# Will this change to a Trainium2 kernel pass its check?

The kernel runs 3 model parts in a row (opt350, modernb, gemma1b) on the 8 cores of one Trainium2 chip. It is written with Tile and Bass and kept as a source tree under src/, which a build step joins into one file. The check builds it, runs it in the instruction-level simulator with the race detector on, and compares the outputs with a reference. The source before the change passes.

## The change

~~~diff
--- a/src/common/consts.py
+++ b/src/common/consts.py
@@ -1,63 +1,68 @@
 import numpy as np
 from concourse import bass
 from src.common.base import ALU, BF16, F32, MASKED, P
+from src.common.lanes import FREE
 class Consts:
     def __init__(self, ctx):
-        self.nc, self.arena = ctx.nc.real, ctx.arena
-        self.ident = self._ident()
+        self.ctx, self.nc, self.arena = ctx, ctx.nc.real, ctx.arena
+        self.ident = self.make("ident", [P, P], [[-1, P]])
+        self.causal = self.arena("causal")
+        self.nc.gpsimd.memset(self.causal[:], 0.0)
+        self.select(self.causal[:], [[-1, P]], 0, 1, ALU.is_ge, MASKED)
         self.ones = self.arena.small.tile([P, P], BF16, name="ones", bufs=1)
         self.nc.gpsimd.memset(self.ones[:], 1.0)
+        self.row_pick = self.make("row_pick", [6, 6, 64], [[-1, 6], [0, 64]])
+    def select(self, ap, pattern, base, mult, op, fill):
+        self.nc.gpsimd.affine_select(out=ap, in_=ap, pattern=pattern, compare_op=op, fill=fill, base=base, channel_multiplier=mult)
+    def make(self, name, shape, pattern, base=0, mult=1):
+        t = self.arena.small.tile(list(shape), BF16, name=name, bufs=1)
+        self.nc.gpsimd.memset(t[:], 0.0)
+        self.select(t[:], pattern, base, mult, ALU.not_equal, 1.0)
+        return t
     def core_number(self):
-        self.pid = self.nc.gpsimd.partition_id()
+        self.pid = self.nc.sync.partition_id()
         table = self.nc.inline_tensor(np.arange(8, dtype=np.float32).reshape(8, 1), name="core_numbers")
         self.core = self.arena.small.tile([P, 1], F32, name="core", bufs=1)
-        self.nc.gpsimd.dma_start(out=self.core[:], in_=table[bass.ds(self.pid, 1), :].to_broadcast([P, 1]))
-    def masks(self):
-        self.half_pick, self.half_mask = self.half_select(), self.half_causal()
-        self.group = self.group_sum()
-        self.row_pick = self._tile("row_pick", [6, 6, 64])
-        self._select(self.row_pick[:], [[-1, 6], [0, 64]], 0, 1, ALU.not_equal, 1.0)
-        self.same32 = self.combine("same32", 32, [0.25] * 4)
-        self.same64 = self.combine("same64", 64, [0.5] * 2)
-    def _tile(self, name, shape, value=0.0, dtype=BF16):
-        t = self.arena.small.tile(list(shape), dtype, name=name, bufs=1)
-        self.nc.gpsimd.memset(t[:], value)
-        return t
-    def _select(self, ap, pattern, base, mult, op, fill):
-        self.nc.gpsimd.affine_select(out=ap, in_=ap, pattern=pattern, compare_op=op, fill=fill, base=base, channel_multiplier=mult)
-    def _ident(self):
-        t = self._tile("ident", [P, P])
-        self._select(t[:], [[-1, P]], 0, 1, ALU.not_equal, 1.0)
-        return t
-    def half_select(self):
-        t = self.arena("half_pick")
-        self.nc.gpsimd.memset(t[:], 0.0)
+        self.nc.sync.dma_start(out=self.core[:], in_=table[bass.ds(self.pid, 1), :].to_broadcast([P, 1]))
+    def products(self):
+        nc, A, ident = self.ctx.nc, self.arena, self.ident
+        rep = {}
+        for m in (16, 32, 64):
+            t = rep[m] = A(f"rep{m}")
+            nc.vector.tensor_copy(out=t[:].rearrange("r (k q) -> r k q", q=m), in_=ident[:m, :m].unsqueeze(1).to_broadcast([m, P // m, m]))
+        yield FREE
+        pat = A.bank([P, 2, P])
+        for i, m in enumerate((32, 64)):
+            nc.tensor.matmul(out=pat[:, i], lhsT=rep[m][:], rhs=rep[m][:], start=True, stop=True)
+        one = A.bank([P, 16 + 64])
+        nc.tensor.matmul(out=one[:, :16], lhsT=rep[16][:], rhs=ident[:16, :16], start=True, stop=True)
+        nc.tensor.matmul(out=one[:, 16:], lhsT=rep[64][:], rhs=ident[:64, :64], start=True, stop=True)
+        yield FREE
+        pick, fold = A("half_pick"), A("fold64")
+        nc.vector.memset(pick[:], 0.0)
         for b in range(2):
-            for half in range(2):
-                self._select(t[:, b, 64 * b : 64 * b + 64], [[-1, 64]], -64 * half, 1, ALU.not_equal, 1.0)
-        return t
-    def half_causal(self):
-        whole, t = self.arena("causal"), self.arena("half_causal")
-        self.nc.gpsimd.memset(whole[:], 0.0)
-        self._select(whole[:], [[-1, P]], 0, 1, ALU.is_ge, MASKED)
+            nc.vector.tensor_copy(out=pick[:, b, 64 * b : 64 * b + 64], in_=one[:, 16:])
+        nc.scalar.copy(out=fold[:], in_=pat[:, 1])
+        yield FREE
+        ps = A.bank([P, 2, P])
         for b in range(2):
-            for half in range(2):
-                self.nc.vector.tensor_copy(out=t[64 * half : 64 * half + 64, b], in_=whole[64 * b : 64 * b + 64])
-        return t
-    def group_sum(self):
-        one = self._tile("group_one", [P, 16])
-        for k in range(8):
-            self._select(one[:], [[-1, 16]], -16 * k, 1, ALU.not_equal, 1.0)
-        t = self._tile("group_sum", [P, 4, 64])
+            half = slice(64 * b, 64 * b + 64)
+            nc.tensor.matmul(out=ps[:, b], lhsT=fold[half], rhs=self.causal[half], start=True, stop=True)
+        yield FREE
+        self.half_pick, self.half_mask = pick, A("half_causal")
+        nc.scalar.copy(out=self.half_mask[:], in_=ps[:])
+        self.same32, self.same64 = self.combine("same32", pat[:, 0], 32, [0.25] * 4), self.combine("same64", pat[:, 1], 64, [0.5] * 2)
+        self.third32 = self.combine("third32", pat[:, 0], 32, [1 / 3, 1 / 3, 1 / 3, 0.0])
+        self.third64 = self.combine("third64", pat[:, 1], 64, [2 / 3, 1 / 3])
+        self.group = A.small.tile([P, 4, 64], BF16, name="group", bufs=1)
+        nc.vector.memset(self.group[:], 0.0)
         for g in range(4):
-            self.nc.vector.tensor_copy(out=t[:, g, 16 * g : 16 * g + 16], in_=one[:])
-        return t
-    def combine(self, name, m, weights):
-        t = self._tile(name, [P, P], dtype=F32)
-        for k in range(1 - P // m, P // m):
-            self._select(t[:], [[-1, P]], m * k, 1, ALU.not_equal, 1.0)
-        for j, w in enumerate(weights):
-            part = t[m * j : m * (j + 1)]
-            self.nc.vector.tensor_scalar(out=part, in0=part, scalar1=w, scalar2=None, op0=ALU.mult)
+            nc.vector.tensor_copy(out=self.group[:, g, 16 * g : 16 * g + 16], in_=one[:, :16])
+        yield FREE
+    def combine(self, name, pattern, m, weights):
+        t = self.arena.small.tile([P, P], F32, name=name, bufs=1)
+        for j, w in enumerate(weights if len(set(weights)) > 1 else weights[:1]):
+            part = slice(m * j, m * (j + 1)) if len(set(weights)) > 1 else slice(0, P)
+            self.ctx.nc.vector.tensor_scalar(out=t[part], in0=pattern[part], scalar1=w, scalar2=None, op0=ALU.mult)
         return t
 
--- a/src/gemma1b/load.py
+++ b/src/gemma1b/load.py
@@ -29,6 +29,8 @@
     for i, name in enumerate(GAINS):
         nc.scalar.dma_start(out=A("g_gain_rows")[i : i + 1], in_=row(name))
     ctx.g = small = {}
+    index = small["index"] = A.small.tile([P, SEQ, 4], F32, name="g_index", bufs=1)
+    nc.real.gpsimd.iota(index[:], pattern=[[-1, SEQ], [-32, 4]], base=0, channel_multiplier=1, allow_small_or_imprecise_dtypes=True)
     for name, src in (("g_qn", row("g_qn")), ("g_kn", row("g_kn")), ("cos", ins["gemma1b_cos"][:, :]), ("sin", ins["gemma1b_sin"][:, :])):
         width = src.shape[1]
         small[name] = A.small.tile([P, width], BF16, name=f"g_{name}", bufs=1)
@@ -42,7 +44,7 @@
             nc.tensor.matmul(out=ps[32 * j : 32 * j + 32, :width], lhsT=ctx.consts.row_pick[:4, i, :32], rhs=raw[:, at : at + width], start=True, stop=True, tile_position=(0, 32 * j))
         banks.append(ps)
         small[name] = A.small.tile([P, WIDE], F32, name=f"g_{name}", bufs=1)
-        nc.real.gpsimd.memset(small[name][:], 0.0)
+        nc.vector.memset(small[name][:, 256:], 0.0)
         yield FREE
     for name, ps in zip(GAINS, banks):
         for rows, cols in ((slice(0, 128), slice(0, 256)), (slice(0, 32), slice(256, 384))):
@@ -50,10 +52,8 @@
         yield FREE
     twice = A.work("g_twice", [P, 1], F32)
     nc.vector.tensor_scalar(out=twice[:], in0=ctx.consts.core[:], scalar1=2.0, scalar2=None, op0=ALU.mult)
-    index = A.small.tile([P, SEQ, 4], F32, name="g_index", bufs=1)
-    nc.real.gpsimd.iota(index[:], pattern=[[-1, SEQ], [-32, 4]], base=0, channel_multiplier=1, allow_small_or_imprecise_dtypes=True)
     own = small["own"] = A.small.tile([P, SEQ, 4], BF16, name="g_own", bufs=1)
-    nc.vector.tensor_scalar(out=own[:], in0=index[:], scalar1=twice[:], scalar2=None, op0=ALU.is_equal)
+    nc.vector.tensor_scalar(out=own[:], in0=small["index"][:], scalar1=twice[:], scalar2=None, op0=ALU.is_equal)
     yield
 def transpose_keys(ctx):
     yield ctx.stream.need("g_k")
--- a/src/modernb/plan.py
+++ b/src/modernb/plan.py
@@ -22,9 +22,9 @@
     Buf("m_pt", (128, 3, 3, 96), BF16, "m_attn1", "m_attn1"),
     Buf("m_raw0", (32, 2, 32), BF16, "o_load", "o_qkv1"),
     Buf("m_raw1", (32, 2, 32), BF16, "o_load", "o_qkv1"),
-    Buf("m_gap0", (32, T), F32, "o_qkv0", "o_qkv0"),
-    Buf("m_gap1", (32, T), F32, "o_qkv0", "o_qkv0"),
-    Buf("m_gapf", (32, 4, FAST_KEYS), F32, "o_qkv0", "o_qkv0"),
+    Buf("m_gap0", (32, T), F32, "o_load", "o_qkv1"),
+    Buf("m_gap1", (32, T), F32, "o_load", "o_qkv1"),
+    Buf("m_gapf", (32, 4, FAST_KEYS), F32, "o_load", "o_qkv1"),
     Buf("m_qf", (64, HH * 3, 32), BF16, "m_attnf", "m_attnf"),
     Buf("m_pf", (96, HH, FAST_KEYS), BF16, "m_attnf", "m_attnf"),
     Buf("m_ef", (96, HH, FAST_KEYS), BF16, "m_attnf", "m_attnf"),
--- a/src/modernb/tables.py
+++ b/src/modernb/tables.py
@@ -3,13 +3,13 @@
 from src.common.lanes import FREE
 from src.modernb.config import FAST_KEYS, REACH, SETS
 def load_rope(ctx):
-    pool = ctx.nc.real.gpsimd
+    nc = ctx.nc.real
     for s in SETS[:2]:
         first, raw = 0 if s.block == 0 else 128, ctx.arena(f"m_raw{s.name}")
-        pool.memset(raw[:], 0.0)
+        nc.gpsimd.memset(raw[:], 0.0)
         for n, name in enumerate(("cos", "sin")):
             src = ctx.ins[f"modernb_{name}"][first : first + 8 * s.own, :].rearrange("(s t) c -> s t c", s=8)
-            pool.dma_start(out=raw[: s.own, n], in_=src[bass.ds(ctx.consts.pid, 1)].rearrange("o t c -> (o t) c"))
+            nc.sync.dma_start(out=raw[: s.own, n], in_=src[bass.ds(ctx.consts.pid, 1)].rearrange("o t c -> (o t) c"))
 def rope(ctx, s):
     nc, A, raw = ctx.nc, ctx.arena, ctx.arena(f"m_raw{s.name}")
     ps = A.bank([96, 2, 32])
@@ -26,43 +26,34 @@
     nc.vector.tensor_tensor(out=gap[:], in0=gap[:], in1=gap[:], op=ALU.mult)
     nc.vector.tensor_scalar(out=t[:], in0=gap[:], scalar1=float(REACH**2), scalar2=MASKED, op0=ALU.is_gt, op1=ALU.mult)
     return t
-def window(ctx, s):
-    nc, A = ctx.nc, ctx.arena
-    gap = A("m_gap" + s.name)
-    first, step = (0, 16.0) if s.block == 0 else (128, 32.0)
-    iota = lambda ap, pattern, base: nc.gpsimd.iota(ap, pattern=pattern, base=base, channel_multiplier=1, allow_small_or_imprecise_dtypes=True)
-    iota(gap[:, :128], [[-1, 128]], first)
-    for h in range(2):
-        iota(gap[:, 128 * (h + 1) : 128 * (h + 2)], [[-32, 8], [-1, 16]], first - 128 - 16 * h)
-    here = A.work("m_here", [32, 1], F32)
-    nc.vector.tensor_scalar(out=here[:], in0=ctx.consts.core[:32], scalar1=step, scalar2=None, op0=ALU.mult)
-    nc.vector.tensor_scalar(out=gap[:], in0=gap[:], scalar1=here[:], scalar2=None, op0=ALU.add)
-    return windowed(ctx, f"m_window{s.name}", gap)
-def fast_window(ctx):
-    gap = ctx.arena("m_gapf")
-    ctx.nc.gpsimd.iota(gap[:], pattern=[[0, 4], [-1, FAST_KEYS]], base=1, channel_multiplier=2, allow_small_or_imprecise_dtypes=True)
-    return windowed(ctx, "m_windowf", gap)
+def gaps(ctx):
+    iota = lambda ap, pattern, base, mult=1: ctx.nc.real.gpsimd.iota(ap, pattern=pattern, base=base, channel_multiplier=mult, allow_small_or_imprecise_dtypes=True)
+    for s in SETS[:2]:
+        gap, first = ctx.arena("m_gap" + s.name), 0 if s.block == 0 else 128
+        iota(gap[:, :128], [[-1, 128]], first)
+        for h in range(2):
+            iota(gap[:, 128 * (h + 1) : 128 * (h + 2)], [[-32, 8], [-1, 16]], first - 128 - 16 * h)
+    iota(ctx.arena("m_gapf")[:], [[0, 4], [-1, FAST_KEYS]], 1, 2)
 def picks(ctx):
-    out = {}
+    ctx.m["pick"] = out = {}
     for name, m, ranges, cols, step in (("0", 32, 3, 32, 2), ("1", 64, 2, 32, 2), ("fast", 32, 3, 8, 4)):
-        t = ctx.consts._tile(f"m_pick{name}", [P, ranges, cols])
+        t = ctx.arena.small.tile([P, ranges, cols], BF16, name=f"m_pick{name}", bufs=1)
         used = min(cols, m // step)
-        ctx.consts._select(t[:, :, :used], [[-m, ranges], [-step, used]], 1 - step, 1, ALU.not_equal, 1.0)
+        ctx.nc.real.gpsimd.memset(t[:], 0.0)
+        ctx.consts.select(t[:, :, :used], [[-m, ranges], [-step, used]], 1 - step, 1, ALU.not_equal, 1.0)
         out[name] = t
-    return out
-def ropes(ctx):
-    ctx.m["rope"] = {}
+def tables(ctx):
+    nc, m = ctx.nc, ctx.m
+    m["rope"], m["window"] = {}, {}
     for s in SETS[:2]:
-        ctx.m["rope"][s.name] = rope(ctx, s)
+        m["rope"][s.name] = rope(ctx, s)
         yield FREE
-def tables(ctx):
-    m = ctx.m
-    m["window"] = {}
-    for s in SETS[:2]:
-        m["window"][s.name] = window(ctx, s)
+        gap, here = ctx.arena("m_gap" + s.name), ctx.arena.work("m_here", [32, 1], F32)
+        nc.vector.tensor_scalar(out=here[:], in0=ctx.consts.core[:32], scalar1=float(s.own), scalar2=None, op0=ALU.mult)
+        nc.vector.tensor_scalar(out=gap[:], in0=gap[:], scalar1=here[:], scalar2=None, op0=ALU.add)
+        m["window"][s.name] = windowed(ctx, f"m_window{s.name}", gap)
         yield FREE
-    m["window"]["f"] = fast_window(ctx)
-    m["pick"] = picks(ctx)
-    m["combine"] = {"0": ctx.consts.combine("m_same0", 32, [1 / 3, 1 / 3, 1 / 3, 0.0]), "1": ctx.consts.combine("m_same1", 64, [2 / 3, 1 / 3])}
-    yield
+    m["window"]["f"] = windowed(ctx, "m_windowf", ctx.arena("m_gapf"))
+    m["combine"] = {"0": ctx.consts.third32, "1": ctx.consts.third64}
+    yield FREE
 
--- a/src/opt350/load.py
+++ b/src/opt350/load.py
@@ -27,7 +27,7 @@
     x = ctx.ins["opt350_x"][b.cols, :].rearrange("(s t) (j c) -> s j t c", s=8, j=rows.ranges)
     for j in range(rows.ranges):
         src = x[bass.ds(ctx.consts.pid, 1), j].rearrange("o t c -> (o t) c")
-        nc.gpsimd.dma_start(out=ctx.arena(f"o_xown{b.i}")[rows.part(j)], in_=src)
+        nc.sync.dma_start(out=ctx.arena(f"o_xown{b.i}")[rows.part(j)], in_=src)
 def load_weights(ctx):
     A, ins, load = ctx.arena, ctx.ins, ctx.stream.load
     load("o_wo", matrix(A("o_wo")[:], ins["opt350_w_o"][:, :]))
--- a/src/opt350/plan.py
+++ b/src/opt350/plan.py
@@ -7,7 +7,9 @@
     "opt350_w_up": (None, EIGHT), "opt350_b_up": (EIGHT,), "opt350_w_down": (EIGHT, None),
 }
 BUFS = [
-    Buf("causal", (128, 128), BF16, "o_load", "o_load"),
+    Buf("causal", (128, 128), BF16, "o_load", "o_qkv0"),
+    *(Buf(f"rep{m}", (m, 128), BF16, "o_qkv0", "o_qkv0") for m in (16, 32, 64)),
+    Buf("fold64", (128, 128), BF16, "o_qkv0", "o_qkv0"),
     Buf("half_pick", (128, 2, 128), BF16, "o_load", "o_attn1b"),
     Buf("half_causal", (128, 2, 128), BF16, "o_load", "o_attn1b"),
     Buf("vector_rows", (34, 128), BF16, "o_load", "o_qkv0"),
--- a/src/schedule.py
+++ b/src/schedule.py
@@ -26,7 +26,7 @@
 PHASES = [
     ("o_load", "", ""),
     ("", "", "o_qkv0 o_attn0"),
-    ("m_load_a", "o_mix0 o_proj0 o_gather0", "o_qkv1"),
+    ("m_load_a", "o_mix0 gains o_proj0 o_gather0", "o_qkv1 tables"),
     ("m_load_f", "o_ffn0", "o_attn1"),
     ("g_load_k", "o_sum0 m_norm0 m_qkv0 m_keys0", "o_attn1b o_mix1 o_proj1 o_gather1"),
     ("g_load_w", "m_attnf m_projf m_ffnf g_in", "o_ffn1"),
@@ -39,9 +39,11 @@
 PHASE_OF = {name: i for i, row in enumerate(PHASES) for names in row for name in names.split()}
 def stages(ctx):
     return {
-        "o_qkv0": lambda: [qkv.transpose_x(ctx, B0), turn_columns(ctx), m_tables.tables(ctx), qkv.qkv(ctx, B0)],
-        "o_attn0": lambda: [attention.attend(ctx, B0.tiles), load.early_gains(ctx), m_tables.ropes(ctx), g_load.constants(ctx)],
+        "o_qkv0": lambda: [ctx.consts.products(), qkv.transpose_x(ctx, B0), turn_columns(ctx), qkv.qkv(ctx, B0)],
+        "o_attn0": lambda: [attention.attend(ctx, B0.tiles)],
         "o_mix0": lambda: [proj.exchange_mix(ctx, B0)],
+        "gains": lambda: [load.early_gains(ctx)],
+        "tables": lambda: [m_tables.tables(ctx), g_load.constants(ctx)],
         "o_qkv1": lambda: [qkv.transpose_x(ctx, B1), qkv.qkv(ctx, B1)],
         "o_proj0": lambda: [proj.project(ctx, B0)],
         "o_gather0": lambda: [proj.gather_x1(ctx, B0)],
@@ -101,11 +103,12 @@
     load.load_rows(ctx)
     g_load.load_vectors(ctx)
     load.load_weights(ctx)
-    ctx.consts.masks()
     ctx.consts.core_number()
     for b in BLOCKS:
         load.load_own(ctx, b)
     m_tables.load_rope(ctx)
+    m_tables.picks(ctx)
+    m_tables.gaps(ctx)
 def turn_columns(ctx):
     ctx.columns.turn()
     yield FREE
~~~

## Review

The change moves constants, tables and the gains into other stages. Which files make up src/ and where could placement and phases be defined?

~~~text
$ wc -l src/*
    1 src/NAME
  206 src/build.py
   89 src/common/arena.py
   12 src/common/base.py
   62 src/common/consts.py
    8 src/common/exchange.py
   19 src/common/gelu.py
   90 src/common/lanes.py
    6 src/common/norms.py
   16 src/common/pe.py
   28 src/common/stream.py
   51 src/common/tiled.py
   20 src/common/vectors.py
   87 src/gemma1b/attention.py
   13 src/gemma1b/config.py
   66 src/gemma1b/ffn.py
   24 src/gemma1b/finish.py
   72 src/gemma1b/load.py
   42 src/gemma1b/plan.py
   86 src/gemma1b/qkv.py
   42 src/gemma1b/tiled.py
    9 src/main.py
   89 src/modernb/attention.py
   17 src/modernb/config.py
   56 src/modernb/ffn.py
   12 src/modernb/finish.py
   23 src/modernb/keys.py
   12 src/modernb/load.py
   52 src/modernb/plan.py
   64 src/modernb/qkv.py
   67 src/modernb/tables.py
   69 src/opt350/attention.py
   18 src/opt350/config.py
   34 src/opt350/ffn.py
   32 src/opt350/finish.py
   45 src/opt350/load.py
   51 src/opt350/plan.py
   44 src/opt350/proj.py
   35 src/opt350/qkv.py
  126 src/schedule.py
 1895 total
~~~

The list shows arena.py, lanes.py, stream.py and schedule.py, which are likely the ones that decide memory and order. How do work and bank in arena.py pick their slots in lines 79-89?

~~~text
$ cat -n src/common/arena.py | sed -n '76,89p'
76	        n = self.turns[name] = self.turns.get(name, -1) + 1
77	        t = self(name)
78	        return t[:, n % t.shape[1]]
79	    def work(self, name, shape, dtype, bufs=2):
80	        name = f"{name}_{self.lane}"
81	        return self.small.tile(list(shape), dtype, name=name, tag=name, bufs=bufs)
82	    def const(self, value):
83	        if value not in self.consts:
84	            t = self.consts[value] = self.small.tile([128, 1], F32, name=f"const{len(self.consts)}", bufs=1)
85	            self.tc.nc.gpsimd.memset(t[:], value)
86	        return self.consts[value]
87	    def bank(self, shape, dtype=F32, tag=None):
88	        tag = "fast" if self.lane == "fast" else tag or "main"
89	        return self.banks.tile(list(shape), dtype, name=tag, tag=tag, bufs={"fast": 3, "main": 4}.get(tag, 1))
~~~

arena.bank (87-89) gives tag main four slots and fast three. Hazards: PSUM reuse of pat and one, arena phases. What do lanes.py 81-90 order?

~~~text
$ cat -n src/common/lanes.py | sed -n '78,90p'
78	            now = busy["tensor"]
79	            late = [lane for lane in open_ if self.ready[lane] > now + 0.3]
80	            pick = open_[0] if len(open_) == 1 or not late else min(open_, key=lambda lane: self.ready[lane]) if len(late) == 2 else next(x for x in open_ if x not in late)
81	            self.step(pick, todo[pick])
82	def ordered(tc):
83	    E = mybir.EngineType
84	    return tc.manual_schedule(engines={E.PE, E.Activation, E.DVE})
85	def skewed(n, *stages):
86	    for r in range(n + len(stages) - 1):
87	        for i in reversed(range(len(stages))):
88	            if 0 <= r - i < n:
89	                stages[i](r - i)
90	                yield FREE
~~~

What does schedule.py do in 80-126, and in which order do load, constants and phases run?

~~~text
$ cat -n src/schedule.py | sed -n '80,126p'
80	        "m_ffn1": lambda: [m_ffn.ffn(ctx, SET1)],
81	        "m_out": lambda: [m_finish.publish(ctx, SET0), m_finish.publish(ctx, SET1)],
82	    }
83	def loads(ctx):
84	    return {
85	        "o_load": lambda: first_loads(ctx),
86	        "m_load_a": lambda: m_load.load_attn(ctx),
87	        "m_load_f": lambda: m_load.load_ffn(ctx),
88	        "g_load_k": lambda: g_load.load_keys(ctx, "k"),
89	        "g_load_w": lambda: g_load.load_qkv(ctx),
90	        "g_load_v": lambda: g_load.load_keys(ctx, "v"),
91	        "g_load_o": lambda: g_load.load_o(ctx),
92	        "g_load_u": lambda: g_load.load_up(ctx),
93	        "g_load_d": lambda: g_load.load_down(ctx),
94	    }
95	def first_loads(ctx):
96	    ctx.consts = Consts(ctx)
97	    load.load_x(ctx)
98	    ctx.nc.scalar.preload_act_table_set("natural_log_exp_and_others")
99	    ctx.columns = Columns(ctx, [f"opt350_{n}" for n in load.COLUMNS] + [f"modernb_{n}" for n in m_load.COLUMNS])
100	    load.load_rest_of_x(ctx)
101	    load.load_rows(ctx)
102	    g_load.load_vectors(ctx)
103	    load.load_weights(ctx)
104	    ctx.consts.masks()
105	    ctx.consts.core_number()
106	    for b in BLOCKS:
107	        load.load_own(ctx, b)
108	    m_tables.load_rope(ctx)
109	def turn_columns(ctx):
110	    ctx.columns.turn()
111	    yield FREE
112	def run(tc, ins, outs, stack):
113	    arena = Arena(tc, opt_plan.BUFS + m_plan.BUFS + g_plan.BUFS, PHASE_OF)
114	    arena.open(stack)
115	    ctx = SimpleNamespace(tc=tc, nc=Meter(tc.nc), ins=ins, outs=outs, arena=arena, m={})
116	    ctx.stream, lanes = Stream(ctx), Lanes(ctx)
117	    make, fetch = stages(ctx), loads(ctx)
118	    with ordered(tc):
119	        for phase, (load_, fast, main) in enumerate(PHASES):
120	            arena.now, arena.lane = phase, "main"
121	            for name in load_.split():
122	                fetch[name]()
123	            lanes.run([(n, whole(make[n])) for n in fast.split()], [(n, whole(make[n])) for n in main.split()])
124	def whole(make):
125	    for gen in make():
126	        yield from gen
~~~

lanes.py 82-84 lists PE, Activation and DVE for manual_schedule. What do docs/ say about it, and about offsets and done sections?

~~~text
$ grep -rnE 'tile_critical|shared_outs|manual_schedule|offset=|done=' docs
(library or docs, not printed)
~~~

The grep in docs/ pointed to 02-tile.md lines 48-89 and 118-200, on offsets, peers' writes and done sections. What orders a shared slot?

~~~text
$ cat -n docs/trainium-docs/programming-models/02-tile.md | sed -n '46,112p'
(library or docs, not printed)
~~~

The same page in docs/ was pointed to at lines 135-194 by that grep. What does the page leave to the kernel to order?

~~~text
$ cat -n docs/trainium-docs/programming-models/02-tile.md | sed -n '133,206p'
(library or docs, not printed)
~~~

Line 171 of the docs page names, among what Tile leaves unordered in ordinary code too, one PSUM bank written by matmuls of different row tiles; ps takes fold rows 0-63 and 64-127. What do docs/ say of row tiles and banks?

~~~text
$ grep -rnE 'row.tile|row tiles|row.group|same (PSUM )?bank|concurrent.*matmul|tile_position' docs/trainium-docs
(library or docs, not printed)
~~~

The library counts beside docs/, since the simulator decides. Where does lib/concourse infer tile_position from operand partitions or check row tiles in one bank?

~~~text
$ grep -rnE 'row.tile|row_tile|row.group.*bank|bank.*row.group|tile_position( is|=None|:).*|infer.*tile_position' lib/concourse
(library or docs, not printed)
~~~

The grep named race_detector.pyi line 47 on row tiles. When does that detector report two row tiles in a bank?

~~~text
$ cat -n lib/concourse/race_detector.pyi | sed -n '25,90p'
(library or docs, not printed)
~~~

The grep in docs/ named 01-tensor-engine.md line 433, where row tiles are told to use a bank of their own. What conditions stand there, about lines 425-440, on row position, size and ordering?

~~~text
$ cat -n docs/trainium-docs/engines/01-tensor-engine.md | sed -n '426,442p'
(library or docs, not printed)
~~~

Line 433 of the engine page and the docstring treat two row tiles writing the same quadrant of one bank, with no order between them, as a conflict; by line 431 the row position follows from where lhsT and rhs start in SBUF. Does existing code in src anywhere write one bank from two row tiles, and with what ordering?

~~~text
$ grep -rnE 'tensor\.matmul\(|nop\(|drain|accumulate\(' src
src/opt350/attention.py:13:        nc.tensor.matmul(out=s[:], lhsT=qT[rows, i * 128 : n], rhs=kT[rows, lo : lo + width], start=True, stop=not last)
src/opt350/attention.py:16:                nc.tensor.matmul(out=s[:, width - 128 :], lhsT=pick[rows, b], rhs=mask[rows, b], start=False, stop=b == 1)
src/opt350/attention.py:55:        accumulate(nc, mix[i][:, h], [(pt[u][:, j], v[:, j, h * HD : (h + 1) * HD]) for j in range(i + 1)])
src/opt350/qkv.py:32:        accumulate(nc, ps[:, i - first], pairs)
src/gemma1b/tiled.py:11:    nc.tensor.matmul(out=ps[:], lhsT=ctx.consts.same32[:], rhs=part[:], start=True, stop=True)
src/gemma1b/tiled.py:37:            ctx.nc.tensor.matmul(out=out, lhsT=lhsT, rhs=rhs, start=i == 0, stop=i == n - 1, tile_position=(0, 32 * j))
src/gemma1b/finish.py:14:    accumulate(nc, z[:], [(ctx.consts.ident[:], parts[:, r]) for r in range(8)])
src/gemma1b/attention.py:23:                    nc.tensor.matmul(out=out[rows, :w], lhsT=qT[:, c, b], rhs=rhs, start=c == 0, stop=c == 1, tile_position=(0, rows.start))
src/gemma1b/attention.py:73:            nc.tensor.matmul(out=out[rows], lhsT=lhsT, rhs=rhs, start=i == 0, stop=i == CH, tile_position=(0, 32 * b))
src/gemma1b/ffn.py:45:                nc.tensor.matmul(out=ps[32 * j : 32 * j + 32, n], lhsT=hT[:, k], rhs=w[:, k, n, j * FT : (j + 1) * FT], start=k == 0, stop=k == KC - 1, tile_position=(0, 32 * j))
src/gemma1b/load.py:42:            nc.tensor.matmul(out=ps[32 * j : 32 * j + 32, :width], lhsT=ctx.consts.row_pick[:4, i, :32], rhs=raw[:, at : at + width], start=True, stop=True, tile_position=(0, 32 * j))
src/gemma1b/qkv.py:15:            nc.tensor.matmul(out=out, lhsT=ident[:96, 32 * src : 32 * src + 32], rhs=y[:, col : col + n], start=done == 0, stop=done + n == width, tile_position=(0, 32 * j))
src/gemma1b/qkv.py:55:                nc.tensor.matmul(out=ps[32 * j : 32 * j + 32], lhsT=hT[:, k], rhs=w[:, k, first + j], start=k == 0, stop=k == KC - 1, tile_position=(0, 32 * j))
src/gemma1b/qkv.py:75:        nc.tensor.matmul(out=ps[:, c], lhsT=q[:, c * 128 : (c + 1) * 128], rhs=own[:], start=True, stop=True)
src/gemma1b/qkv.py:79:        nc.tensor.matmul(out=ps[:, c], lhsT=kv[:32, c * 128 : (c + 1) * 128], rhs=own[:32, :, 0], start=True, stop=True)
src/gemma1b/qkv.py:83:        nc.tensor.matmul(out=ps[:, b], lhsT=own[32:64, b, 1:2], rhs=kv[32:64], start=True, stop=True)
src/modernb/tables.py:17:        nc.tensor.matmul(out=ps[32 * j : 32 * j + 32], lhsT=ctx.consts.ident[:32, :32], rhs=raw[:], start=True, stop=True, tile_position=(0, 32 * j))
src/modernb/attention.py:11:            ctx.nc.tensor.matmul(out=mix[rows, head // 2], lhsT=lhsT, rhs=rhs, start=c == 0, stop=c == chunks - 1, tile_position=(0, rows.start))
src/modernb/attention.py:23:            nc.tensor.matmul(out=sc[rows], lhsT=ident[:32, :32], rhs=ctx.m["window"][s.name][:], start=True, stop=False, tile_position=(0, 32 * j))
src/modernb/attention.py:27:                nc.tensor.matmul(out=sc[rows, 128 * c : 128 * c + 128], lhsT=qT[:, h, rows], rhs=k, start=False, stop=c == 2, tile_position=(0, 32 * j))
src/modernb/attention.py:64:        nc.tensor.matmul(out=sc[rows], lhsT=ident[:32, :32], rhs=ctx.m["window"]["f"][:], start=True, stop=False, tile_position=(0, 32 * j))
src/modernb/attention.py:67:            nc.tensor.matmul(out=sc[rows, h], lhsT=qf[:, 3 * h + j], rhs=both[:, 1, h, j, :6], start=False, stop=h == HH - 1, tile_position=(0, 32 * j))
src/modernb/keys.py:9:            nc.tensor.matmul(out=ps[:, j - lo], lhsT=pick[:, j], rhs=y[:], start=True, stop=True)
src/common/tiled.py:19:            nc.tensor.matmul(out=out[rows.part(j)], lhsT=lhsT, rhs=rhs, start=first and i == 0, stop=last and i == n - 1, tile_position=(0, rows.m * j), skip_group_check=resume)
src/common/tiled.py:35:    nc.tensor.matmul(out=ps[:], lhsT=combine[:n], rhs=mv[:n], start=True, stop=True)
src/common/pe.py:8:def accumulate(nc, out, pairs, first=True, last=True):
src/common/pe.py:11:        nc.tensor.matmul(out=out, lhsT=lhsT, rhs=rhs, start=first and i == 0, stop=last and i == n - 1)
src/common/pe.py:15:        accumulate(nc, out, some, i == 0, i + at_once >= len(pairs))
~~~

The src grep showed no nop or drain, and attention.py 13-16 keeps pick and mask on the same rows as qT. Remaining question for the check: does the detector report the two halves written into ps?

## Verdict

1. The change builds half_causal on the tensor engine. ps = A.bank([P, 2, P]) takes 2*128*4 = 1024 bytes per partition, in one bank. Matmul b=0 reads fold[0:64] and causal[0:64], matmul b=1 reads rows 64-127; both write partitions 0-127 of ps.
2. Before: half_causal wrote this mask with vector copies (consts.py), without PSUM.
3. Now: the start partitions give row tiles at 0 and 64 (engine page, line 431). Line 171 of the Tile page leaves it to the kernel to order matmuls of different row tiles that write one bank; src/ has no nop or drain. PsumBankConflict (race_detector.pyi 44-49) names this case. attention.py 13-16 avoids it: pick and mask use the same rows as qT. This risk weighs most and likely fires. pat and one start at row 0.
4. PSUM slots: pat, one and ps are three of four main slots (arena.py 89); whole (schedule.py 124) runs generators one by one. Closed.
5. Phases: m_raw and m_gap end at o_qkv1, phase 2, where tables now runs. Closed.
6. Reused bytes: for tiles placed by offset, line 48 of the Tile page has the first write held until earlier tiles on those bytes are done with. Closed on documentation.

Forecast: data race.

## The check

~~~text
tile_stack_opt350_modernb_gemma1b.py: 38 modules, 1729 lines
E   concourse.bass_interp.WorkerRaceCondition: Worker process crashed during simulation: 2 (exit code 1), 3 (exit code 1), 4 (exit code 1), 5 (exit code 1), 6 (exit code 1), 7 (exit code 1), 8 (exit code 1)
E   Worker 2 raised bass_rust.PsumBankConflict: PSUM bank conflict (core 1): PE WRITE(main_288) and the earlier PE WRITE(main_288) both use PSUM bank 2, partitions 0-31, and nothing orders them: the earlier instruction is PE instruction #10 and engine PE is only synchronized with PE instructions through #4. PSUM collision: two Tensor Engine matmuls from different row tiles (stationary operands at SBUF partitions 0 and 64, tiling mode 64x128) write the same PSUM bank quadrant (partitions 0-127 and 0-127) without ordering. The PE array runs different row tiles of one tiling mode concurrently; on trn2 this is NRT error 1004 (PSUM_COLLISION) at 4 or more fp32 columns per matmul and silently wrong sums at 1-2 columns. Order the two with a semaphore wait, or put them on different banks. (neuron-cc's scheduler fences such pairs, in a pass concourse does not run; Tile serializes the accesses to each PSUM bank.)
E   Prior Instruction I-289 :  PE Matmult wait:S[Pool_88]>=4 out=[dt.float32@main_288_set:[[256, 128], [1, 128]]] in=[dt.bfloat16@causal_110_set:[[128, 64], [1, 128]], dt.bfloat16@fold64_283_set:[[128, 64], [1, 128]]] start_tensor_calc=True stop_tensor_calc=True tile_size=(64, 128) tile_position=(0, 0) ldweights=False  layer=timed_kernel
E   Current Instruction I-290 :  PE Matmult out=[dt.float32@main_288_set+128:[[256, 128], [1, 128]]] in=[dt.bfloat16@causal_110_set+8192:[[128, 64], [1, 128]], dt.bfloat16@fold64_283_set+8192:[[128, 64], [1, 128]]] start_tensor_calc=True stop_tensor_calc=True tile_size=(64, 128) tile_position=(64, 0) ldweights=False  update:S[PE_88]+=2 layer=timed_kernel
E   Prior WRITE AP: PhysicalAccessPattern(ap=[[256, 128], [1, 128]], offset=0, dtype=dt.float32, dynamic_ap_info=None, memref='main_288', memsetref='main_288_set', shape_register=None, bass_ap=None)
E   Current WRITE AP: PhysicalAccessPattern(ap=[[256, 128], [1, 128]], offset=128, dtype=dt.float32, dynamic_ap_info=None, memref='main_288', memsetref='main_288_set', shape_register=None, bass_ap=None)
E   Prior Instruction Traceback:
E     File "test_sim_stack_opt350_modernb_gemma1b.py", line 1161, in test_tile_stack_opt350_modernb_gemma1b
E       _rtest()
E     File "test_sim_stack_opt350_modernb_gemma1b.py", line 867, in test_tile_stack_opt350_modernb_gemma1b
E       _ret = tile_stack_opt350_modernb_gemma1b_kernel(tc, ins, outs)
E     File "src/main.py:9, in tile_stack_opt350_modernb_gemma1b_kernel
E       schedule__run(tc, ins, outs, stack)
E     File "src/schedule.py:126, in schedule__run
E       lanes.run([(n, schedule__whole(make[n])) for n in fast.split()], [(n, schedule__whole(make[n])) for n in main.split()])
E     File "src/common/lanes.py:81, in run
E       self.step(pick, todo[pick])
E     File "src/common/lanes.py:62, in step
E       says = next(gen)
E     File "src/schedule.py:129, in schedule__whole
E       yield from gen
E     File "src/common/consts.py:50, in products
E       nc.tensor.matmul(out=ps[:, b], lhsT=fold[half], rhs=self.causal[half], start=True, stop=True)
E     File "src/common/lanes.py:36, in counted
E       return call(*args, **kw)
E   Current Instruction Traceback:
E     File "test_sim_stack_opt350_modernb_gemma1b.py", line 1161, in test_tile_stack_opt350_modernb_gemma1b
E       _rtest()
E     File "test_sim_stack_opt350_modernb_gemma1b.py", line 867, in test_tile_stack_opt350_modernb_gemma1b
E       _ret = tile_stack_opt350_modernb_gemma1b_kernel(tc, ins, outs)
E     File "src/main.py:9, in tile_stack_opt350_modernb_gemma1b_kernel
E       schedule__run(tc, ins, outs, stack)
E     File "src/schedule.py:126, in schedule__run
E       lanes.run([(n, schedule__whole(make[n])) for n in fast.split()], [(n, schedule__whole(make[n])) for n in main.split()])
E     File "src/common/lanes.py:81, in run
E       self.step(pick, todo[pick])
E     File "src/common/lanes.py:62, in step
E       says = next(gen)
E     File "src/schedule.py:129, in schedule__whole
E       yield from gen
...
E       nc.tensor.matmul(out=ps[:, b], lhsT=fold[half], rhs=self.causal[half], start=True, stop=True)
E     File "src/common/lanes.py:36, in counted
E       return call(*args, **kw)
E   (The other workers' errors are in this exception's `raised`, and on stderr.)
1 failed
~~~

## Finding the cause

The check answered that the detector reports I-289 and I-290, both writing main_288 in bank 2 from row tiles 0 and 64. What exact lines around products in src/common/consts.py allocate ps, fill it and read it back?

~~~text
$ cat -n src/common/consts.py | sed -n '28,68p'
28	        nc, A, ident = self.ctx.nc, self.arena, self.ident
29	        rep = {}
30	        for m in (16, 32, 64):
31	            t = rep[m] = A(f"rep{m}")
32	            nc.vector.tensor_copy(out=t[:].rearrange("r (k q) -> r k q", q=m), in_=ident[:m, :m].unsqueeze(1).to_broadcast([m, P // m, m]))
33	        yield FREE
34	        pat = A.bank([P, 2, P])
35	        for i, m in enumerate((32, 64)):
36	            nc.tensor.matmul(out=pat[:, i], lhsT=rep[m][:], rhs=rep[m][:], start=True, stop=True)
37	        one = A.bank([P, 16 + 64])
38	        nc.tensor.matmul(out=one[:, :16], lhsT=rep[16][:], rhs=ident[:16, :16], start=True, stop=True)
39	        nc.tensor.matmul(out=one[:, 16:], lhsT=rep[64][:], rhs=ident[:64, :64], start=True, stop=True)
40	        yield FREE
41	        pick, fold = A("half_pick"), A("fold64")
42	        nc.vector.memset(pick[:], 0.0)
43	        for b in range(2):
44	            nc.vector.tensor_copy(out=pick[:, b, 64 * b : 64 * b + 64], in_=one[:, 16:])
45	        nc.scalar.copy(out=fold[:], in_=pat[:, 1])
46	        yield FREE
47	        ps = A.bank([P, 2, P])
48	        for b in range(2):
49	            half = slice(64 * b, 64 * b + 64)
50	            nc.tensor.matmul(out=ps[:, b], lhsT=fold[half], rhs=self.causal[half], start=True, stop=True)
51	        yield FREE
52	        self.half_pick, self.half_mask = pick, A("half_causal")
53	        nc.scalar.copy(out=self.half_mask[:], in_=ps[:])
54	        self.same32, self.same64 = self.combine("same32", pat[:, 0], 32, [0.25] * 4), self.combine("same64", pat[:, 1], 64, [0.5] * 2)
55	        self.third32 = self.combine("third32", pat[:, 0], 32, [1 / 3, 1 / 3, 1 / 3, 0.0])
56	        self.third64 = self.combine("third64", pat[:, 1], 64, [2 / 3, 1 / 3])
57	        self.group = A.small.tile([P, 4, 64], BF16, name="group", bufs=1)
58	        nc.vector.memset(self.group[:], 0.0)
59	        for g in range(4):
60	            nc.vector.tensor_copy(out=self.group[:, g, 16 * g : 16 * g + 16], in_=one[:, :16])
61	        yield FREE
62	    def combine(self, name, pattern, m, weights):
63	        t = self.arena.small.tile([P, P], F32, name=name, bufs=1)
64	        for j, w in enumerate(weights if len(set(weights)) > 1 else weights[:1]):
65	            part = slice(m * j, m * (j + 1)) if len(set(weights)) > 1 else slice(0, P)
66	            self.ctx.nc.vector.tensor_scalar(out=t[part], in0=pattern[part], scalar1=w, scalar2=None, op0=ALU.mult)
67	        return t
~~~

A second bank for ps needs a free main slot, since arena.py line 89 gives main four. Which lines of src/ take a bank, so that the ones written around products in phase 1 can be counted?

~~~text
$ grep -rnE '\.bank\(' src
src/opt350/proj.py:17:    y = A.bank([128, rows.width])
src/opt350/finish.py:10:    ps = A.bank([128, rows.width])
src/opt350/attention.py:11:        s = A.bank([128, width])
src/opt350/attention.py:46:        ps = A.bank([128, TT, 128], BF16)
src/opt350/attention.py:54:            mix[i] = A.bank([128, HEADS, HD], tag="mix")
src/opt350/attention.py:65:            mt = A.bank([128, 128], BF16)
src/opt350/ffn.py:12:        ps = A.bank([128, b.groups, 8, 16])
src/opt350/ffn.py:26:            ps = A.bank([128, 512])
src/opt350/qkv.py:10:        ps = A.bank([128, KC, 128], BF16)
src/opt350/qkv.py:22:    ps = A.bank([128, b.n])
src/opt350/qkv.py:25:    ps = A.bank([128, b.n])
src/opt350/qkv.py:29:    ps = A.bank([128, n, 128])
src/gemma1b/tiled.py:10:    ps = A.bank([128, 1])
src/gemma1b/tiled.py:18:    ps = A.bank([128, 3, 128], BF16)
src/gemma1b/tiled.py:27:    ps = ctx.arena.bank(list(shape))
src/gemma1b/finish.py:13:    z = A.bank([128, WIDE])
src/gemma1b/attention.py:10:    banks = [(0, A.bank([128, 512])), (512, A.bank([128, 512])), (1024, A.bank([128, WIDTH - 1024]))]
src/gemma1b/attention.py:60:        ps = A.bank([128, n, 128], BF16)
src/gemma1b/attention.py:66:    out = A.bank([64, HD])
src/gemma1b/attention.py:80:    ps = A.bank([128, 2, 64], BF16)
src/gemma1b/ffn.py:41:    ps = A.bank([128, 2, FT])
src/gemma1b/ffn.py:53:    pst = A.bank([FC, 2, 128], BF16)
src/gemma1b/load.py:42:        ps = A.bank([P, WIDE])
src/gemma1b/load.py:66:                ps = A.bank([128, 8, 128], BF16)
src/gemma1b/qkv.py:51:    psq, pskv = A.bank([128, HD]), A.bank([64, HD])
src/gemma1b/qkv.py:73:    ps = A.bank([128, 2, SEQ, HEADS])
src/gemma1b/qkv.py:77:    ps = A.bank([128, 2, SEQ])
src/gemma1b/qkv.py:81:    ps = A.bank([1, SEQ, HD])
src/modernb/tables.py:15:    ps = A.bank([96, 2, 32])
src/modernb/attention.py:21:        sc, qT = A.bank([96, T]), A(f"m_qT{s.name}")
src/modernb/attention.py:37:        ps = A.bank([128, 3, 96], BF16)
src/modernb/attention.py:45:            mix[s.name] = A.bank([128, KC, 32], tag="mix")
src/modernb/attention.py:61:    sc = A.bank([96, HH, FAST_KEYS])
src/modernb/attention.py:78:    pt_ps, pt = A.bank([FAST_KEYS, HH, 96], BF16), A("m_ptf")
src/modernb/attention.py:84:    mix = A.bank([128, KC, 32])
src/modernb/ffn.py:19:    x2 = A.bank([96, 256], tag="mix")
src/modernb/ffn.py:39:        w, ps = A(f"m_w{name}"), A.bank([96, HIDDEN.width])
src/modernb/qkv.py:33:    qk, v_ps = A.bank([96, 2, 256]), A.bank([96, 256])
src/modernb/qkv.py:54:    ps = A.bank([64, 2, HH, 96], BF16)
src/modernb/keys.py:7:        ps = A.bank([8, hi - lo, 256])
(47 lines in all)
~~~

The reads showed lines 47-53 of consts.py with one bank ps for both halves, and the grep over src/ printed 40 of its 47 lines, none from src/common; products takes pat, one and ps first in phase 1. Does a second bank for the second half end the conflict in the run?

The message is a PsumBankConflict on core 1: PE I-289 and I-290 both write main_288, PSUM bank 2, from row tiles at partitions 0 and 64 (tile_size 64x128), and nothing orders them. Both come from consts.py line 50, in the loop of lines 48-50 that the change added: line 47 takes one bank for ps, b=0 multiplies fold64 and causal rows 0-63 into ps[:, 0], and b=1 multiplies rows 64-127 into ps[:, 1]. Different columns of ps do not help here: by the message, different row tiles of one tiling mode run concurrently, and these two write the same bank quadrants without ordering. Before the change half_causal copied the mask with vector instructions. The patch gives each half its own bank. pat and one hold two of the four main slots, and the two halves take the other two.

~~~diff
--- a/src/common/consts.py
+++ b/src/common/consts.py
@@ -44,13 +44,14 @@
             nc.vector.tensor_copy(out=pick[:, b, 64 * b : 64 * b + 64], in_=one[:, 16:])
         nc.scalar.copy(out=fold[:], in_=pat[:, 1])
         yield FREE
-        ps = A.bank([P, 2, P])
+        ps = [A.bank([P, P]) for _ in range(2)]
         for b in range(2):
             half = slice(64 * b, 64 * b + 64)
-            nc.tensor.matmul(out=ps[:, b], lhsT=fold[half], rhs=self.causal[half], start=True, stop=True)
+            nc.tensor.matmul(out=ps[b][:], lhsT=fold[half], rhs=self.causal[half], start=True, stop=True)
         yield FREE
         self.half_pick, self.half_mask = pick, A("half_causal")
-        nc.scalar.copy(out=self.half_mask[:], in_=ps[:])
+        for b in range(2):
+            nc.scalar.copy(out=self.half_mask[:, b], in_=ps[b][:])
         self.same32, self.same64 = self.combine("same32", pat[:, 0], 32, [0.25] * 4), self.combine("same64", pat[:, 1], 64, [0.5] * 2)
         self.third32 = self.combine("third32", pat[:, 0], 32, [1 / 3, 1 / 3, 1 / 3, 0.0])
         self.third64 = self.combine("third64", pat[:, 1], 64, [2 / 3, 1 / 3])
~~~

The check will likely pass: the two matmuls write different banks, so no PsumBankConflict remains there, and four main slots hold pat, one and both halves without a cycle, since the last readers of all four are written before the next bank is taken. The mask values stay the same.

~~~text
tile_stack_opt350_modernb_gemma1b.py: 38 modules, 1730 lines
Relative error of output 0 in the simulator: 4.240e-03
Relative error of output 1 in the simulator: 6.571e-03
Relative error of output 2 in the simulator: 9.390e-03
1 passed
~~~

The fix was run again with one part left out at a time (lines of the changed kernel):
- src/common/consts.py:47: needed; without it: E   AssertionError: matmul output partition dimension mismatch: expected 128 (lhsT free dimension), but got 2
- src/common/consts.py:50: needed; without it: E   TypeError: list indices must be integers or slices, not tuple
- src/common/consts.py:53: needed; without it: E   TypeError: 'list' object is not an instance of 'AP'

## Why

In src/common/consts.py, products wrote one PSUM tile, ps, with two matmuls: the first took rows 0-63 of fold64 and causal into ps[:, 0], the second rows 64-127 into ps[:, 1]. The check raised PsumBankConflict on core 1: I-289 and I-290, from row tiles at partitions 0 and 64, both write main_288 in bank 2, and nothing orders them. With a bank for each half and the copy into half_causal split in two, the check passed. The runs with a part left out ended in shape or type errors, so they do not separate the parts of the patch.

To carry away: two unordered matmuls from the two partition halves into one bank failed here, while separate banks held, as did src/opt350/attention.py 13-16, where the matmuls into s share the same operand rows.

Read before the verdict: src/common/arena.py:76-89, src/common/lanes.py:78-90, src/schedule.py:80-126, docs/trainium-docs/programming-models/02-tile.md:46-112, docs/trainium-docs/programming-models/02-tile.md:133-206, lib/concourse/race_detector.pyi:25-90, docs/trainium-docs/engines/01-tensor-engine.md:426-442.
